# Will this change to a Trainium2 kernel pass its check?

The kernel runs 3 model parts in a row (pythia, phi, minicpm) on the 8 cores of one Trainium2 chip. It is written with Tile and Bass and kept as a source tree under src/, which a build step joins into one file. The check builds it, runs it in the instruction-level simulator with the race detector on, and compares the outputs with a reference. The source before the change passes.

## The change

~~~diff
--- a/src/common/buffers.py
+++ b/src/common/buffers.py
@@ -15,6 +15,6 @@
         self.mixT = self.place("mixT", [P, len(MIX), cfg.tokens])
     def open_hidden(self):
         self.hid = self.place("hid", [P, HIDDEN, self.cfg.tokens])
-    def wide(self, name, t):
-        return self.place(name, [P, WIDTH], at=t * WIDTH * 2)
+    def wide(self, name, i):
+        return self.place(name, [P, WIDTH], at=i * WIDTH * 2)
 
--- a/src/common/down.py
+++ b/src/common/down.py
@@ -1,13 +1,14 @@
 from src.common.dense import COLS, HIDDEN, MIX
 from src.common.evac import Evac
 from src.common.kit import P, WIDTH
-def down(kit, cfg, d, buf, weights, part):
+def down(kit, cfg, parts, buf, weights, order=range(WIDTH // COLS)):
     nc, evac = kit.nc, Evac(kit)
-    cols = cfg.columns(d)
     steps = [(buf.hid, j, j, P) for j in range(HIDDEN)] + [(buf.mixT, m, HIDDEN + m, n) for m, (_, n) in enumerate(MIX)]
-    for c in range(WIDTH // COLS):
-        bank = kit.arena.bank("mm", [P, COLS])
-        for i, (src, row, w, n) in enumerate(steps):
-            nc.tensor.matmul(bank[:], lhsT=src[:n, row, cols], rhs=weights[c][:n, w, :], start=i == 0, stop=i == len(steps) - 1)
-        evac.copy(part[:, c * COLS : (c + 1) * COLS], bank[:])
+    for c in order:
+        for d, part in parts.items():
+            bank = kit.arena.bank("mm", [P, COLS])
+            for i, (src, row, w, n) in enumerate(steps):
+                lhsT = src[:n, row, cfg.columns(d)]
+                nc.tensor.matmul(bank[:], lhsT=lhsT, rhs=weights[c][:n, w, :], start=i == 0, stop=i == len(steps) - 1)
+            evac.copy(part[:, c * COLS : (c + 1) * COLS], bank[:])
 
--- a/src/common/emit.py
+++ b/src/common/emit.py
@@ -1,7 +1,8 @@
+from src.common.exchange import LATE
 from src.common.kit import BF16, CORES, OWN, P, QUARTER
 def emit_rows(kit, y, landing, out):
     every = kit.arena.place(landing, [P, CORES, QUARTER], BF16)
-    kit.wire.gather(every[:], y)
+    kit.wire.gather(every[:], y, stream=LATE)
     rows = out.rearrange("(r t a) (q f) -> q t a r f", t=2, a=OWN, q=4)
     for q in range(4):
         for t in range(2):
--- a/src/common/exchange.py
+++ b/src/common/exchange.py
@@ -1,21 +1,18 @@
 from src.common.kit import CORES
 GROUP = [list(range(CORES))]
+LATE = "late"
 class Wire:
     def __init__(self, kit):
         self.kit = kit
-    def _cast(self, pairs, **pattern):
+    def _cast(self, pairs, stream=None, **pattern):
         tc, dsts = self.kit.tc, [d for d, _ in pairs]
-        with tc.collective(replica_groups=GROUP, shared_outs=dsts, sems=1) as cc:
+        with tc.collective(replica_groups=GROUP, shared_outs=dsts, sems=1, stream=stream) as cc:
             total = sum(cc.remote_dma_broadcast_einops(d, s, remote_sem=cc.sems[0], **pattern) for d, s in pairs)
             cc.wait_inc(cc.sems[0], total, acquire=dsts)
-    def scatter_tokens(self, dst, src):
-        self._cast([(dst, src)], rearrange="R (S a) c -> S (R a) c")
+    def scatter_tokens(self, dst, src, stream=None):
+        self._cast([(dst, src)], stream, rearrange="R (S a) c -> S (R a) c")
     def scatter(self, dst, src):
         self._cast([(dst, src)], rearrange="R p S f -> S p R f")
-    def gather_tokens(self, dst, src):
-        n = src.shape[1] // 2
-        pairs = [(dst[:, i : i + n], src[:, i : i + n]) for i in (0, n)]
-        self._cast(pairs, repeat="R p x m -> S p x R m")
-    def gather(self, dst, src):
-        self._cast([(dst, src)], repeat="R p f -> S p R f")
+    def gather(self, dst, src, stream=None):
+        self._cast([(dst, src)], stream, repeat="R p f -> S p R f")
 
--- a/src/common/layout.py
+++ b/src/common/layout.py
@@ -1,57 +1,86 @@
-RING = 93_952
 BANK_BYTES = 2048
-_A = RING
+_A, _B, _C, _D, _E = 0, 66_560, 117_760, 138_240, 158_720
+ARENA_BYTES = 196_096
+_UP = 10_240
+_DOWN = 13_312
 SBUF = {
-    "p_h_att": _A,
-    "p_h_mlp": _A + 20_480,
-    "p_x": _A + 40_960,
-    "p_qk": _A + 61_440,
-    "p_v": _A + 66_560,
-    "p_qkT": _A + 40_960,
-    "p_prob": _A + 49_152,
-    "p_probT": _A + 55_296,
-    "p_hid": _A + 69_120,
-    "p_mixT": _A + 79_360,
-    "p_part": _A,
-    "p_recv": _A + 20_480,
-    "p_resid0": _A + 61_440,
-    "p_resid1": _A + 64_000,
-    "p_y0": _A + 66_560,
-    "p_y1": _A + 67_840,
-    "p_bout": _A + 51_200,
-    "p_out0": _A + 51_200,
-    "p_out1": _A + 10_240,
-    "f_h": _A + 40_960,
-    "f_qk": _A,
-    "f_v": _A + 2_560,
-    "f_qkT": _A + 3_840,
-    "f_prob": _A + 20_480,
-    "f_probT": _A + 23_552,
-    "f_hid": _A + 69_120,
-    "f_mixT": _A + 79_360,
-    "f_part": _A + 51_200,
-    "f_recv": _A + 40_960,
-    "f_scaled": _A + 36_864,
-    "f_bout": _A + 36_864,
-    "f_resid": _A + 61_440,
-    "f_y": _A + 64_000,
-    "f_out": _A + 51_200,
+    "p_h_att": _A + 38_400,
+    "p_h_mlp": _C,
+    "p_x": _D,
+    "p_qk": _A + 58_880,
+    "p_v": _A + 64_000,
+    "p_qkT": _D,
+    "p_prob": _D + 8_192,
+    "p_probT": _D + 14_336,
+    "p_hid": _E,
+    "p_mixT": _E + 10_240,
+    "p_part": _E + 13_312,
+    "p_recv": _E + 23_552,
+    "p_resid0": _D + 10_240,
+    "p_resid1": _D + 12_800,
+    "p_bout": _D + 15_360,
+    "p_y0": _D + 17_920,
+    "p_y1": _D + 19_200,
+    "p_out0": _B + 51_200 - 10_240,
+    "p_out1": _B + 51_200 - 10_240,
+    "f_h_land": _C + 10_240,
+    "f_h": _D,
+    "f_scaled": _C + 10_240,
+    "f_qk": _E,
+    "f_v": _E + 2_560,
+    "f_qkT": _E + 3_840,
+    "f_prob": _C + 10_240,
+    "f_probT": _C + 13_312,
+    "f_hid": _E + 13_312,
+    "f_mixT": _E + 10_240,
+    "f_part": _E + 23_552,
+    "f_recv": _E,
+    "f_resid": _D + 10_240,
+    "f_bout": _D + 15_360,
+    "f_y": _D + 19_200,
+    "f_out": _E + 23_552,
     "m_latT": _A,
     "m_shares": _A,
+    **{f"p_wqkv{i}": _A + i * 9_600 for i in range(4)},
+    **{f"p_wup{i}": _B + i * _UP for i in range(5)},
+    **{f"p_wdown{i}": _A + i * _DOWN for i in range(5)},
+    **{f"f_wqkv{i}": _B + i * 9_600 for i in range(4)},
+    "f_wup0": _B + 38_400,
+    "f_wup1": _C,
+    **{f"f_wup{i + 2}": _A + i * _DOWN for i in range(3)},
+    **{f"f_wdown{i}": _A + (3 + i) * _DOWN for i in range(2)},
+    **{f"f_wdown{i + 2}": _B + i * _DOWN for i in range(3)},
+    "m_w_q": _C + 10_240,
+    "m_w_uk": _C + 29_440,
+    "m_lat0": _B + 39_936,
+    "m_rot0": _B + 48_128,
+    "m_w_kv": _B + 49_664,
+    **{f"m_lat{i + 1}": _B + i * _DOWN for i in range(3)},
+    **{f"m_rot{i + 1}": _B + i * _DOWN + 8_192 for i in range(3)},
+    "m_w_uv": _A + 3 * _DOWN,
+    "m_w_o": _A + 3 * _DOWN + 10_240,
+    "m_w_gate": _C,
+    "m_w_up": _A,
+    "m_w_down": _B,
 }
-def _stack(at, **sizes):
+def _stack(spans, **sizes):
+    spans = list(spans)
+    at, end = spans.pop(0)
     for name, size in sizes.items():
+        size = (size + 31) // 32 * 32
+        while at + size > end:
+            at, end = spans.pop(0)
         SBUF[f"m_{name}"] = at
-        at += (size + 31) // 32 * 32
-    return at
-ARENA_BYTES = _stack(
-    _A + 82_432,
-    x_send=1280, x_recv=1280, x_sum=320, mine=320, every=2560, rms_square=320, rms_scaled=320,
-    q_rows=320, q_send=960, q_every=960, q_rot=1280, rot_part=640, rot_out=320, key_out=32,
-    down=32, key=32, fresh=32, fresh_rows=2048, prob0=1280, prob1=1280, ctxT=640, mix=160, ukT=2560,
+        at += size
+_stack(
+    [(_E + 33_792, ARENA_BYTES), (_E + 18_432, _E + 23_552), (_E + 11_776, _E + 13_312), (_D + 12_800, _D + 15_360)],
+    x_recv=1280, x_sum=320, mine=320, q_rows=320, rot_part=640, rot_out=320, key_out=32, down=32, key=32, fresh=32,
+    every=2560, ukT=2560, ctxT=640, mix=160, fresh_rows=2048,
 )
+SBUF |= {"m_x_send": SBUF["m_fresh_rows"], "m_rms_square": SBUF["m_rot_part"], "m_rms_scaled": SBUF["m_rot_part"] + 320}
+SBUF |= {"m_q_every": SBUF["m_x_recv"], "m_q_rot": _D + 16_640, "m_q_send": _D + 15_360, "m_prob0": _C + 10_240 + 19_200, "m_prob1": _B + 38_400}
 _stack(
-    _A + 10_240,
+    [(_A + 10_240, _A + 36_864)],
     mix_every=1280, att=320, att_every=2560, middle=1280, late_square=2560, late_scaled=2560, h=1280,
     gate=1024, hid=512, share=1280, y=1280,
 )
--- a/src/common/stream.py
+++ b/src/common/stream.py
@@ -1,19 +1,9 @@
 from src.common.kit import BF16
-from src.common.layout import RING
 class Stream:
     def __init__(self, kit):
-        self.kit, self.pos = kit, 0
-    def tile(self, name, shape):
-        size = 2
-        for n in shape[1:]:
-            size *= n
-        size = (size + 31) // 32 * 32
-        if self.pos + size > RING:
-            self.pos = 0
-        at, self.pos = self.pos, self.pos + size
-        return self.kit.arena.place(name, shape, BF16, at=at)
+        self.kit = kit
     def load(self, name, shape, parts):
-        tile = self.tile(name, shape)
+        tile = self.kit.arena.place(name, shape, BF16)
         for view, src in parts:
             self.kit.nc.sync.dma_start(out=view(tile), in_=src)
         return tile
--- a/src/minicpm/plan.py
+++ b/src/minicpm/plan.py
@@ -19,8 +19,9 @@
         self.w_uv = self.kit.stream.load("m_w_uv", [P, LAT_CHUNKS, WIDTH], [(lambda t: t[:], src)])
     def out(self):
         self.w_o = self._rows("w_o", OWN_COLS)
+    def gate(self):
+        self.w_gate = self._rows("w_gate", OWN_HIDDEN)
     def mlp(self):
-        self.w_gate = self._rows("w_gate", OWN_HIDDEN)
         self.w_up = self._rows("w_up", OWN_HIDDEN)
         src = self.kit.ins["minicpm_w_down"].rearrange("(i p) n -> p i n", p=HID_TILE)
         self.w_down = self.kit.stream.load("m_w_down", [P, HID_TILES, WIDTH], [(lambda t: t[:HID_TILE], src)])
--- a/src/phi/enter.py
+++ b/src/phi/enter.py
@@ -1,13 +1,20 @@
-from src.common.kit import BF16, CHUNKS, CORES, P
+from src.common.kit import BF16, CHUNKS, CORES, P, QUARTER
 from src.common.spread import BLOCKS, normalize_owned, turn_owned
 from src.phi.config import CFG
 class Input:
     def __init__(self, kit, y, small):
         rows = normalize_owned(kit, y, CFG.eps)
         mine = turn_owned(kit, rows, small.g_a, small.b_a)
+        land = kit.arena.place("f_h_land", [P, CORES, QUARTER], BF16)
+        kit.wire.gather(land[:], mine[:])
         self.every = kit.arena.place("f_h", [P, CHUNKS, CFG.tokens], BF16)
-        tokens = self.every[:].rearrange("p x (r m) -> p x r m", r=CORES)
-        kit.wire.gather_tokens(tokens, mine[:].rearrange("p (x m) -> p x m", x=CHUNKS))
+        self._sort(kit, land)
+    def _sort(self, kit, land):
+        nc = kit.nc
+        src = land[:].rearrange("p r (x m) -> p x r m", x=CHUNKS)
+        dst = self.every[:].rearrange("p x (r m) -> p x r m", r=CORES)
+        for copy, part in ((nc.vector.tensor_copy, slice(0, 10)), (nc.scalar.copy, slice(10, 16)), (nc.gpsimd.tensor_copy, slice(16, 20))):
+            copy(out=dst[:, part], in_=src[:, part])
     def tile(self, t, k):
         return self.all(k)[:, t * P : (t + 1) * P]
     def all(self, k):
--- a/src/phi/finish.py
+++ b/src/phi/finish.py
@@ -1,17 +1,17 @@
 from src.common.down import down
 from src.common.emit import emit_rows
+from src.common.exchange import LATE
 from src.common.fold import fold, residual
 from src.common.kit import BF16, P, QUARTER
 from src.common.loads import load_out_bias
 from src.phi.config import CFG
 def output(kit, buf, weights, x):
     resid = residual(kit, "f_resid", load_out_bias(kit, CFG), x)
-    recv = []
-    for d in range(CFG.tiles):
-        part = buf.wide("part", d)
-        down(kit, CFG, d, buf, weights, part)
-        recv.append(buf.wide("recv", d))
-        kit.wire.scatter_tokens(recv[-1][:], part[:])
+    parts = {d: buf.wide("part", d) for d in range(CFG.tiles)}
+    down(kit, CFG, parts, buf, weights, order=(2, 3, 4, 0, 1))
+    recv = [buf.wide("recv", d) for d in parts]
+    for d, part in parts.items():
+        kit.wire.scatter_tokens(recv[d][:], part[:], stream=LATE)
     y = kit.arena.place("f_y", [P, QUARTER], BF16)
     fold(kit, recv, resid, y)
     return y
--- a/src/pythia/finish.py
+++ b/src/pythia/finish.py
@@ -1,5 +1,6 @@
 from src.common.down import down
 from src.common.emit import emit_rows
+from src.common.exchange import LATE
 from src.common.fold import fold, residual
 from src.common.kit import BF16, P, QUARTER
 from src.common.loads import load_out_bias
@@ -9,12 +10,14 @@
     bias = load_out_bias(kit, CFG)
     return [residual(kit, f"p_resid{half}", bias, own_rows(kit, half)[:]) for half in range(2)]
 def half_output(kit, buf, weights, resid, half):
-    recv = []
-    for d in (2 * half, 2 * half + 1):
-        part = buf.wide("part", d)
-        down(kit, CFG, d, buf, weights, part)
-        recv.append(buf.wide("recv", d))
-        kit.wire.scatter_tokens(recv[-1][:], part[:])
+    parts = {2 * half + u: buf.wide("part", u) for u in range(2)}
+    recv = [buf.wide("recv", u) for u in range(2)]
+    if half:
+        down(kit, CFG, parts, buf, weights)
+    for u, (d, part) in enumerate(parts.items()):
+        if not half:
+            down(kit, CFG, {d: part}, buf, weights)
+        kit.wire.scatter_tokens(recv[u][:], part[:], stream=LATE if half else None)
     y = kit.arena.place(f"p_y{half}", [P, QUARTER], BF16)
     fold(kit, recv, resid[half], y)
     return y
--- a/src/schedule.py
+++ b/src/schedule.py
@@ -39,10 +39,14 @@
     finish.emit_half(kit, y1, 1)
     m = Weights(kit)
     cache = Cache(kit)
-    for b in range(SEQS):
+    m.key_up()
+    m.query()
+    cache.load(0)
+    m.latent()
+    for b in range(1, SEQS):
         cache.load(b)
-    for load in (m.key_up, m.query, m.latent, m.value_up, m.out, m.mlp):
-        load()
+    m.value_up()
+    m.out()
     m_small = MiniSmall(kit, pool)
     send = m_enter.partial_columns(kit, f, f_down, y0)
     x = m_enter.Input(kit, send, m_small)
@@ -55,6 +59,8 @@
     attend = Attend(kit, cache, Fresh(kit, x, m.w_kv, m_small), q)
     for b in range(SEQS):
         attend.sequence(b)
+    m.gate()
+    m.mlp()
     mixed = mix.mix_heads(kit, attend.ctxT, m.w_uv)
     middle = mix.middle(kit, mixed, m.w_o, x.rows())
     hid = m_mlp.gated(kit, middle, m, m_small)
~~~

## Review

The diff rewrites the map in src/common/layout.py, moves load calls in src/schedule.py and adds a stream named late to some collectives. First question: in what order does src/schedule.py issue the loads, the exchanges and the halves, so that the new addresses can be set against lifetimes?

~~~text
$ cat -n src/schedule.py | sed -n '1,75p'
1	from src.common.buffers import Buffers
2	from src.common.evac import Evac
3	from src.common.loads import load_down, load_projections, load_up
4	from src.minicpm import enter as m_enter, finish as m_finish, mix, mlp as m_mlp, query
5	from src.minicpm.attend import Attend
6	from src.minicpm.cache import Cache
7	from src.minicpm.config import SEQS
8	from src.minicpm.fresh import Fresh
9	from src.minicpm.plan import Small as MiniSmall, Weights
10	from src.phi import enter, finish as phi_finish, heads as phi_heads, mlp as phi_mlp
11	from src.phi.config import CFG as PHI
12	from src.phi.plan import Small as PhiSmall
13	from src.pythia import finish, heads, mlp, norm
14	from src.pythia.config import CFG as PYTHIA
15	from src.pythia.plan import Small as PythiaSmall
16	def run(kit, pool):
17	    p = Buffers(kit, PYTHIA)
18	    rows = norm.load_rows(kit, p)
19	    p_small = PythiaSmall(kit, pool)
20	    w_qkv = load_projections(kit, PYTHIA)
21	    w_up = load_up(kit, PYTHIA)
22	    norm.both_norms(kit, p, rows, p_small)
23	    heads.projections(kit, p, w_qkv, p_small)
24	    w_down = load_down(kit, PYTHIA)
25	    heads.attend(kit, p)
26	    mlp.hidden_layer(kit, p, w_up, p_small)
27	    resid = finish.residuals(kit)
28	    y0 = finish.half_output(kit, p, w_down, resid, 0)
29	    f, f_small = Buffers(kit, PHI), PhiSmall(kit, pool)
30	    h = enter.Input(kit, y0, f_small)
31	    y1 = finish.half_output(kit, p, w_down, resid, 1)
32	    finish.emit_half(kit, y0, 0)
33	    f_qkv = load_projections(kit, PHI)
34	    f_up = load_up(kit, PHI)
35	    phi_heads.projections(kit, f, h, f_qkv, f_small)
36	    f_down = load_down(kit, PHI)
37	    phi_heads.attend(kit, f)
38	    phi_mlp.hidden_layer(kit, f, h, f_up, f_small)
39	    finish.emit_half(kit, y1, 1)
40	    m = Weights(kit)
41	    cache = Cache(kit)
42	    for b in range(SEQS):
43	        cache.load(b)
44	    for load in (m.key_up, m.query, m.latent, m.value_up, m.out, m.mlp):
45	        load()
46	    m_small = MiniSmall(kit, pool)
47	    send = m_enter.partial_columns(kit, f, f_down, y0)
48	    x = m_enter.Input(kit, send, m_small)
49	    out = phi_finish.output(kit, f, f_down, y0[:])
50	    evac = Evac(kit)
51	    for b in range(SEQS):
52	        cache.turn(b, evac)
53	    ukT = query.turn_key_up(kit, m.w_uk)
54	    q = query.queries(kit, x, m.w_q, ukT, m_small)
55	    attend = Attend(kit, cache, Fresh(kit, x, m.w_kv, m_small), q)
56	    for b in range(SEQS):
57	        attend.sequence(b)
58	    mixed = mix.mix_heads(kit, attend.ctxT, m.w_uv)
59	    middle = mix.middle(kit, mixed, m.w_o, x.rows())
60	    hid = m_mlp.gated(kit, middle, m, m_small)
61	    m_finish.finish(kit, m_mlp.share(kit, hid, m.w_down), middle)
62	    phi_finish.emit(kit, out)
~~~

src/schedule.py lines 28 to 61 show half 0, the phi entry, half 1, then phi and minicpm, with phi output at 49 between minicpm input and attention. Which code places each tile, and with which shape, for the names that the new map in src/common/layout.py moves?

~~~text
$ grep -rnE 'place\(|\.wide\(|stream\.load|_tile\(|def place|_rows\("' src
src/pythia/norm.py:8:        x = buf.wide("x", t)
src/pythia/norm.py:14:    buf.h_att = buf.place("h_att", [P, CHUNKS, CFG.tokens])
src/pythia/norm.py:15:    buf.h_mlp = buf.place("h_mlp", [P, CHUNKS, CFG.tokens])
src/pythia/finish.py:14:        part = buf.wide("part", d)
src/pythia/finish.py:16:        recv.append(buf.wide("recv", d))
src/pythia/finish.py:18:    y = kit.arena.place(f"p_y{half}", [P, QUARTER], BF16)
src/common/arena.py:8:    def place(self, name, shape, dtype, at=None):
src/common/spread.py:29:    scaled = kit.arena.place("f_scaled", [P, QUARTER], F32)
src/common/stream.py:14:        return self.kit.arena.place(name, shape, BF16, at=at)
src/common/fold.py:3:    out = kit.arena.place(name, [P, QUARTER], F32)
src/common/attention.py:11:        return self.kit.arena.place(f"{self.cfg.tag}_{name}", [P, width], BF16, at=at)
src/common/loads.py:11:        out.append(kit.stream.load(f"{cfg.tag}_wqkv{i}", [P, PIECE, 3 * OWN_ATT], parts))
src/common/loads.py:16:        kit.stream.load(f"{cfg.tag}_wup{i}", [P, CHUNKS, 256], [(lambda t: t[:], src[:, :, i * 256 : (i + 1) * 256])])
src/common/loads.py:28:        out.append(kit.stream.load(f"{cfg.tag}_wdown{c}", [P, HIDDEN + len(MIX), COLS], parts))
src/common/loads.py:43:    total = kit.arena.place(f"{cfg.tag}_bout", [P, QUARTER], F32)
src/common/emit.py:3:    every = kit.arena.place(landing, [P, CORES, QUARTER], BF16)
src/common/buffers.py:7:    def place(self, name, shape, dtype=BF16, at=0):
src/common/buffers.py:9:        return self.kit.arena.place(full, shape, dtype, at=SBUF[full] + at)
src/common/buffers.py:12:        self.qk = self.place("qk", [P, cfg.tiles, 2 * OWN_ATT])
src/common/buffers.py:13:        self.v = self.place("v", [P, cfg.tiles, OWN_ATT])
src/common/buffers.py:14:        self.qkT = self.place("qkT", [HEAD, 2 * HEADS, cfg.tokens])
src/common/buffers.py:15:        self.mixT = self.place("mixT", [P, len(MIX), cfg.tokens])
src/common/buffers.py:17:        self.hid = self.place("hid", [P, HIDDEN, self.cfg.tokens])
src/common/buffers.py:19:        return self.place(name, [P, WIDTH], at=t * WIDTH * 2)
src/phi/enter.py:8:        self.every = kit.arena.place("f_h", [P, CHUNKS, CFG.tokens], BF16)
src/phi/finish.py:11:        part = buf.wide("part", d)
src/phi/finish.py:13:        recv.append(buf.wide("recv", d))
src/phi/finish.py:15:    y = kit.arena.place("f_y", [P, QUARTER], BF16)
src/build.py:20:    return SRC.parent / (module.replace(".", "/") + ".py")
src/build.py:47:        self.prefix = "" if name == "src.main" else name.removeprefix("src.").replace(".", "_") + "__"
src/build.py:181:    def place(name):
src/build.py:186:                place(x)
src/build.py:191:            place(name)
src/build.py:195:        where.append((len(out), name.replace(".", "/") + ".py"))
src/minicpm/fresh.py:13:        down = kit.arena.place("m_down", [P, LAT_CHUNKS, SEQS], F32)
src/minicpm/fresh.py:15:        key = kit.arena.place("m_key", [ROT, SEQS], BF16)
src/minicpm/fresh.py:17:        self.latT = kit.arena.place("m_fresh", [P, LAT_CHUNKS, SEQS], BF16)
src/minicpm/fresh.py:20:        self.rows = kit.arena.place("m_fresh_rows", [1, SEQS, LATENT], BF16)
src/minicpm/mix.py:10:    mine = kit.arena.place("m_mix", [P, PAIRS * SEQS], BF16)
src/minicpm/mix.py:12:    every = kit.arena.place("m_mix_every", [P, CORES, PAIRS, SEQS], BF16)
(77 lines in all)
~~~

The list showed the places of pythia and phi tiles, but broke off inside src/minicpm/mix.py. Which minicpm tiles, placed at the stacked, gate, up, down, probability and query addresses of the new map, have which shapes?

~~~text
$ grep -rnE 'place\(|\.load\(|def |P, .*(F32|BF16)' src/minicpm
src/minicpm/fresh.py:6:    def __init__(self, kit, x, w_kv, small):
src/minicpm/fresh.py:13:        down = kit.arena.place("m_down", [P, LAT_CHUNKS, SEQS], F32)
src/minicpm/fresh.py:15:        key = kit.arena.place("m_key", [ROT, SEQS], BF16)
src/minicpm/fresh.py:17:        self.latT = kit.arena.place("m_fresh", [P, LAT_CHUNKS, SEQS], BF16)
src/minicpm/fresh.py:20:        self.rows = kit.arena.place("m_fresh_rows", [1, SEQS, LATENT], BF16)
src/minicpm/mix.py:3:def mix_heads(kit, ctxT, w_uv):
src/minicpm/mix.py:10:    mine = kit.arena.place("m_mix", [P, PAIRS * SEQS], BF16)
src/minicpm/mix.py:12:    every = kit.arena.place("m_mix_every", [P, CORES, PAIRS, SEQS], BF16)
src/minicpm/mix.py:15:def middle(kit, mix, w_o, rows):
src/minicpm/mix.py:23:    mine = kit.arena.place("m_att", [P, BANDS * TOKENS], BF16)
src/minicpm/mix.py:25:    every = kit.arena.place("m_att_every", [P, CORES, BANDS * TOKENS], BF16)
src/minicpm/mix.py:28:    out = kit.arena.place("m_middle", [P, CHUNKS, TOKENS], BF16)
src/minicpm/query.py:4:def turn_key_up(kit, w_uk):
src/minicpm/query.py:6:    out = kit.arena.place("m_ukT", [NOPE, OWN_HEADS, LAT_CHUNKS, P], BF16)
src/minicpm/query.py:13:def queries(kit, x, w_q, ukT, small):
src/minicpm/query.py:19:    rows = kit.arena.place("m_q_rows", [HEAD, OWN_HEADS, TOKENS], BF16)
src/minicpm/query.py:25:    send = kit.arena.place("m_q_send", [P, CORES, PARTS, SEQS, OWN_HEADS], BF16)
src/minicpm/query.py:32:    every = kit.arena.place("m_q_every", [P, CORES, PARTS, SEQS, OWN_HEADS], BF16)
src/minicpm/query.py:36:def rotate_columns(kit, rows, base, small, name):
src/minicpm/query.py:41:    part = kit.arena.place("m_rot_part", [P, n], F32)
src/minicpm/query.py:43:    out = kit.arena.place(name, [P, n], BF16)
src/minicpm/mlp.py:5:def gated(kit, x, w, small):
src/minicpm/mlp.py:7:    h = kit.arena.place("m_h", [P, CHUNKS, TOKENS], BF16)
src/minicpm/mlp.py:14:    gate = kit.arena.place("m_gate", [HID_TILE, HID_TILES, TOKENS], F32)
src/minicpm/mlp.py:16:    out = kit.arena.place("m_hid", [HID_TILE, HID_TILES, TOKENS], BF16)
src/minicpm/mlp.py:19:def spans():
src/minicpm/mlp.py:21:def share(kit, hid, w_down):
src/minicpm/mlp.py:30:    mine = kit.arena.place("m_share", [P, QUARTER], BF16)
src/minicpm/plan.py:5:    def __init__(self, kit):
src/minicpm/plan.py:7:    def _rows(self, name, cols, chunks=CHUNKS):
src/minicpm/plan.py:9:        return self.kit.stream.load(f"m_{name}", [P, chunks, cols], [(lambda t: t[:], src)])
src/minicpm/plan.py:10:    def key_up(self):
src/minicpm/plan.py:12:        self.w_uk = self.kit.stream.load("m_w_uk", [P, LAT_CHUNKS, OWN_HEADS * NOPE], [(lambda t: t[:], src)])
src/minicpm/plan.py:13:    def query(self):
src/minicpm/plan.py:15:    def latent(self):
src/minicpm/plan.py:17:    def value_up(self):
src/minicpm/plan.py:19:        self.w_uv = self.kit.stream.load("m_w_uv", [P, LAT_CHUNKS, WIDTH], [(lambda t: t[:], src)])
src/minicpm/plan.py:20:    def out(self):
src/minicpm/plan.py:22:    def mlp(self):
src/minicpm/plan.py:26:        self.w_down = self.kit.stream.load("m_w_down", [P, HID_TILES, WIDTH], [(lambda t: t[:HID_TILE], src)])
(83 lines in all)
~~~

The first list also pointed to the place method at src/common/arena.py line 8. How does the arena turn a name of the map into a tile, and does it hold an overlap back until earlier tiles are released?

~~~text
$ cat -n src/common/arena.py | sed -n '1,45p'
1	from src.common.kit import F32
2	from src.common.layout import BANK_BYTES, BANKS, SBUF
3	class Arena:
4	    def __init__(self, sbuf, psum):
5	        self.sbuf, self.psum = sbuf, psum
6	        self.turn = {}
7	        self.count = 0
8	    def place(self, name, shape, dtype, at=None):
9	        self.count += 1
10	        at = SBUF[name] if at is None else at
11	        return self.sbuf.tile(shape, dtype, name=name, tag=f"{name}_{self.count}", offset=at)
12	    def bank(self, role, shape, dtype=F32):
13	        self.count += 1
14	        banks = BANKS[role]
15	        turn = self.turn[role] = self.turn.get(role, -1) + 1
16	        return self.psum.tile(shape, dtype, name=role, tag=f"{role}_{self.count}", offset=banks[turn % len(banks)] * BANK_BYTES)
~~~

src/common/arena.py lines 8 to 11 give each tile a fixed offset and a tag with a count, with no overlap test there; src/minicpm/mlp.py line 14 gives m_gate as F32, and the shape question stays partly open. What does Tile do in lib/concourse with tiles at overlapping fixed offsets, and with the stream argument of a collective?

~~~text
$ grep -rnE 'overlap|[^_a-z]stream: |stream=|offset: .*None|def collective|release.*(last|older)' lib/concourse
(library or docs, not printed)
~~~

Those lines in lib/concourse showed stream parameters in tile_rust.pyi lines 119 and 141, not their semantics; that stays open. m_w_up starts at offset 0, and the last stack, with m_mix_every, m_h and m_gate, starts at 10,240 in the new map. What do the widths in src/minicpm/config.py make the sizes of m_w_gate, m_w_up and m_w_down?

~~~text
$ cat -n src/minicpm/config.py | sed -n '1,30p'
1	from src.common.kit import CORES, P
2	TOKENS = 32
3	SEQS = TOKENS // CORES
4	HEADS = 40
5	OWN_HEADS = HEADS // CORES
6	NOPE, ROT = 64, 32
7	HEAD = NOPE + ROT
8	LATENT = 256
9	LAT_CHUNKS = LATENT // P
10	PAST = 2048
11	BLOCKS = PAST // P
12	OWN_COLS = 320
13	BAND = 64
14	BANDS = OWN_COLS // BAND
15	OWN_HIDDEN = 800
16	HID_TILE = 100
17	HID_TILES = OWN_HIDDEN // HID_TILE
18	PAIRS = HEADS // 2
19	SCALE = 0.102062073
20	EPS = 1e-6
~~~

The minicpm list pointed to src/minicpm/mlp.py lines 5 to 30 for the readers of the three weights. In which order does that file place m_h, m_gate and m_hid and read the gate, up and down weights?

~~~text
$ cat -n src/minicpm/mlp.py | sed -n '1,35p'
1	from src.common.kit import ACT, BF16, CHUNKS, F32, P, QUARTER
2	from src.minicpm.config import HID_TILE, HID_TILES, TOKENS
3	from src.minicpm.enter import rms_columns
4	SPLIT = 512
5	def gated(kit, x, w, small):
6	    nc = kit.nc
7	    h = kit.arena.place("m_h", [P, CHUNKS, TOKENS], BF16)
8	    rms_columns(kit, h[:], x[:], small.g_m, TOKENS, "m_late")
9	    banks = [kit.arena.bank("m_hid", [HID_TILE, HID_TILES, TOKENS]) for _ in range(2)]
10	    for bank, weights in zip(banks, (w.w_gate, w.w_up)):
11	        for i in range(HID_TILES):
12	            for k in range(CHUNKS):
13	                nc.tensor.matmul(bank[:, i, :], lhsT=weights[:, k, i * HID_TILE : (i + 1) * HID_TILE], rhs=h[:, k, :], start=k == 0, stop=k == CHUNKS - 1)
14	    gate = kit.arena.place("m_gate", [HID_TILE, HID_TILES, TOKENS], F32)
15	    nc.scalar.activation(out=gate[:], in_=banks[0][:], func=ACT.Silu)
16	    out = kit.arena.place("m_hid", [HID_TILE, HID_TILES, TOKENS], BF16)
17	    nc.vector.tensor_mul(out[:], gate[:], banks[1][:])
18	    return out
19	def spans():
20	    return ((0, SPLIT), (SPLIT, QUARTER - SPLIT))
21	def share(kit, hid, w_down):
22	    nc = kit.nc
23	    acc = kit.arena.bank("m_out", [P, QUARTER])
24	    for q in range(4):
25	        for first, n in spans():
26	            out = acc[q * TOKENS : (q + 1) * TOKENS, first : first + n]
27	            cols = slice(q * QUARTER + first, q * QUARTER + first + n)
28	            for i in range(HID_TILES):
29	                nc.tensor.matmul(out, lhsT=hid[:, i, :], rhs=w_down[:HID_TILE, i, cols], start=i == 0, stop=i == HID_TILES - 1)
30	    mine = kit.arena.place("m_share", [P, QUARTER], BF16)
31	    nc.vector.tensor_copy(out=mine[:], in_=acc[:])
32	    return mine
~~~

With m_gate at 1,024 bytes and 8 tiles of 32 tokens in F32, src/minicpm/config.py gives m_w_up 800 columns per chunk, and src/minicpm/mlp.py lines 10 to 13 read it after m_h. The second stack lies inside it if the chunk count is near 20. What do the docs say about tiles whose fixed offsets overlap, and about an earlier tile still used after that?

~~~text
$ grep -rnE 'offset=|overlapping|[Rr]eleas|[Dd]eadlock|stream=' docs
(library or docs, not printed)
~~~

The minicpm list pointed to m_mix and m_mix_every in src/minicpm/mix.py lines 10 and 12. What writes and reads them there, and does m_middle, on which m_h rests, follow from m_mix_every?

~~~text
$ cat -n src/minicpm/mix.py | sed -n '1,35p'
1	from src.common.kit import ALU, BF16, CHUNKS, CORES, P
2	from src.minicpm.config import BAND, BANDS, LAT_CHUNKS, NOPE, PAIRS, SEQS, TOKENS
3	def mix_heads(kit, ctxT, w_uv):
4	    nc = kit.nc
5	    acc = kit.arena.bank("m_mix", [P, PAIRS, SEQS])
6	    for h in range(2 * PAIRS):
7	        out = acc[h % 2 * NOPE : (h % 2 + 1) * NOPE, h // 2, :]
8	        for c in range(LAT_CHUNKS):
9	            nc.tensor.matmul(out, lhsT=w_uv[:, c, h * NOPE : (h + 1) * NOPE], rhs=ctxT[:, :, c, h], start=c == 0, stop=c == LAT_CHUNKS - 1)
10	    mine = kit.arena.place("m_mix", [P, PAIRS * SEQS], BF16)
11	    nc.vector.tensor_copy(out=mine[:], in_=acc[:].rearrange("p i t -> p (i t)"))
12	    every = kit.arena.place("m_mix_every", [P, CORES, PAIRS, SEQS], BF16)
13	    kit.wire.gather(every[:].rearrange("p r i t -> p r (i t)"), mine[:])
14	    return every
15	def middle(kit, mix, w_o, rows):
16	    nc = kit.nc
17	    acc = kit.arena.bank("m_att", [P, BANDS, TOKENS])
18	    for m in range(BANDS):
19	        for half in range(2):
20	            out = acc[half * BAND : (half + 1) * BAND, m, :]
21	            for k in range(PAIRS):
22	                nc.tensor.matmul(out, lhsT=w_o[:, k, m * BAND : (m + 1) * BAND], rhs=mix[:, :, k, :], start=k == 0, stop=k == PAIRS - 1)
23	    mine = kit.arena.place("m_att", [P, BANDS * TOKENS], BF16)
24	    nc.vector.tensor_copy(out=mine[:], in_=acc[:].rearrange("p m t -> p (m t)"))
25	    every = kit.arena.place("m_att_every", [P, CORES, BANDS * TOKENS], BF16)
26	    kit.wire.gather(every[:], mine[:])
27	    bands = every[:].rearrange("p r (m s t) -> p (r m) s t", m=BANDS, t=SEQS)
28	    out = kit.arena.place("m_middle", [P, CHUNKS, TOKENS], BF16)
29	    view = out[:].rearrange("p k (s t) -> p k s t", t=SEQS)
30	    for half, engine in enumerate((nc.vector, nc.gpsimd)):
31	        mine = slice(half * BAND, (half + 1) * BAND)
32	        engine.tensor_add(view[mine], bands[mine, half::2], rows[mine])
33	    return out
~~~

src/minicpm/mix.py lines 12 to 33 carry m_mix_every through the attention output into the returned middle, which src/schedule.py line 60 passes to gated. The docs search pointed to trainium-docs/programming-models/02-tile.md lines 48 to 62 for overlapping offsets. Does the first write of an overlapping tile wait for later-issued readers of the tile written earlier?

~~~text
$ cat -n docs/trainium-docs/programming-models/02-tile.md | sed -n '44,96p'
(library or docs, not printed)
~~~

The list of minicpm loads showed one _rows method with a default chunk count in src/minicpm/plan.py line 7. Does it load m_w_up whole at the mapped address?

~~~text
$ cat -n src/minicpm/plan.py | sed -n '1,40p'
1	from src.common.columns import columns
2	from src.common.kit import ALU, BF16, CHUNKS, F32, P, WIDTH
3	from src.minicpm.config import HID_TILE, HID_TILES, LAT_CHUNKS, LATENT, OWN_COLS, OWN_HEADS, OWN_HIDDEN, ROT, HEAD, NOPE
4	class Weights:
5	    def __init__(self, kit):
6	        self.kit = kit
7	    def _rows(self, name, cols, chunks=CHUNKS):
8	        src = self.kit.ins[f"minicpm_{name}"].rearrange("(k c) n -> c k n", k=chunks)
9	        return self.kit.stream.load(f"m_{name}", [P, chunks, cols], [(lambda t: t[:], src)])
10	    def key_up(self):
11	        src = self.kit.ins["minicpm_w_uk"].rearrange("(k c) h e -> c k (h e)", c=P)
12	        self.w_uk = self.kit.stream.load("m_w_uk", [P, LAT_CHUNKS, OWN_HEADS * NOPE], [(lambda t: t[:], src)])
13	    def query(self):
14	        self.w_q = self._rows("w_q", OWN_HEADS * HEAD)
15	    def latent(self):
16	        self.w_kv = self._rows("w_kv", LATENT + ROT)
17	    def value_up(self):
18	        src = self.kit.ins["minicpm_w_uv"].rearrange("(k c) h e -> c k (h e)", c=P)
19	        self.w_uv = self.kit.stream.load("m_w_uv", [P, LAT_CHUNKS, WIDTH], [(lambda t: t[:], src)])
20	    def out(self):
21	        self.w_o = self._rows("w_o", OWN_COLS)
22	    def mlp(self):
23	        self.w_gate = self._rows("w_gate", OWN_HIDDEN)
24	        self.w_up = self._rows("w_up", OWN_HIDDEN)
25	        src = self.kit.ins["minicpm_w_down"].rearrange("(i p) n -> p i n", p=HID_TILE)
26	        self.w_down = self.kit.stream.load("m_w_down", [P, HID_TILES, WIDTH], [(lambda t: t[:HID_TILE], src)])
27	class Small:
28	    def __init__(self, kit, pool):
29	        nc, ins = kit.nc, kit.ins
30	        vectors = [(n, ins[f"minicpm_{n}"]) for n in ("g_a", "g_m", "g_c")] + [(n, ins[f"phi_{n}"]) for n in ("b_o", "b_down")]
31	        cols = columns(kit, "m_cols", vectors, pool)
32	        self.g_a, self.g_m, self.g_c = (cols[n] for n in ("g_a", "g_m", "g_c"))
33	        self.b_out = pool.tile([P, CHUNKS], F32, name="m_bout", tag="m_bout")
34	        nc.vector.tensor_add(self.b_out[:], cols["b_o"], cols["b_down"])
35	        self.cos, self.sin = self._angles(kit, pool)
36	    def _angles(self, kit, pool):
37	        nc, out = kit.nc, []
38	        for n in ("cos", "sin"):
39	            row = kit.tmp("m_row", [1, 4, 2, ROT // 2], BF16)
40	            src = kit.ins[f"minicpm_{n}"].unsqueeze(1).to_broadcast([1, P // 16, ROT // 2])
~~~

The width of m_w_up per partition also needs the number of chunks, which src/minicpm/plan.py takes by name. What are P, WIDTH, CHUNKS and QUARTER, and which pool serves the arena?

~~~text
$ grep -rnE 'CHUNKS\b.* = |^P\b.*=|WIDTH\b.* = |QUARTER\b.* = |Arena\(|sbuf_pool|tile_pool|ARENA_BYTES' src
src/main.py:30:        kit.arena = Arena(pool(tc.sbuf_pool, "arena"), pool(tc.psum_pool, "banks"))
src/main.py:31:        kit.small = pool(tc.sbuf_pool, "small")
src/main.py:32:        fixed = pool(tc.sbuf_pool, "fixed")
src/common/kit.py:7:P = 128
src/common/kit.py:9:WIDTH = 2560
src/common/kit.py:10:CHUNKS = WIDTH // P
src/common/kit.py:11:QUARTER = WIDTH // 4
src/common/layout.py:47:ARENA_BYTES = _stack(
src/minicpm/config.py:9:LAT_CHUNKS = LATENT // P
~~~

src/common/kit.py lines 7 to 10 give 2,560 / 128 = 20 chunks, and src/minicpm/plan.py lines 22 to 24 load m_w_up whole: 20 x 800 x 2 = 32,000 bytes. The page showed that a first write waits for the last use of earlier written tiles on its bytes. src/main.py line 30 gives the arena one SBUF pool, beside a PSUM pool. Does the build find the cycle?

## Verdict

1. The change replaces the weight ring, which ended below the other tiles at 93,952, by fixed addresses. Ring weights and stacked tiles then had separate bytes.
2. m_w_up now starts at 0 and holds 20 x 800 x 2 = 32,000 bytes (src/minicpm/config.py 15, src/common/kit.py 10, src/minicpm/plan.py 24). The new second stack starts at 10,240 with m_mix_every, 1,280 bytes, so bytes 10,240 to 11,520 are shared.
3. The new src/schedule.py issues m.mlp() before mix_heads, so m_w_up is written earlier.
4. The gather into m_mix_every (src/minicpm/mix.py 12-13) must wait for the last use of m_w_up, by the Tile rule for overlapping offsets; src/common/arena.py 8-11 uses those offsets.
5. That last use is the up matmuls of src/minicpm/mlp.py 10-13, which read m_h. m_h comes from middle, which comes from m_mix_every (src/minicpm/mix.py 15-33). The waits close a cycle: the build likely reports a deadlock. The same holds for m_att, at 11,520, and m_att_every, at 11,840.
6. Still open, not closed by lines read: the semaphores of the late stream, whose meaning was not read; the shared part and recv tiles of the pythia halves; the other overlaps of the new map. They weigh less, since the cycle of step 5 should stop the kernel before any run.

Forecast: deadlock.

## The check

~~~text
tile_stack_pythia_phi_minicpm_b.py: 44 modules, 1263 lines
E   concourse.bass_interp.DeadlockException: Deadlock detected!
E   Tile m_mix_every_3921 (needed by I-3922, InstRemoteDMABroadcastHostgenTriggerAnt from src/common/exchange.py:9) is waiting for a slot of tag 'm_mix_every_377' of pool 'arena' (bufs=1); live tiles on the bytes of that tag's free slots: m_w_up_3834.
E   If tiles on the same bytes must be live at the same time, give one of them other bytes, for example with offset= or a larger ring window.
Core 0 deadlocked waiting for tile slot m_mix_every_3921 (space=SB, bytes=163840, tag=Some("m_mix_every_377_arena_95")) in I-3922
(cores stuck: [0]; every core's waits and its program are in check.log)
1 failed
~~~

## Finding the cause

The check confirmed the cycle: m_mix_every waits for m_w_up. The bytes above m_w_up, from 32,000, and between m_w_down and offset 117,760 could hold the late stack. Which tiles in src/minicpm carry the remaining late names, and with which shapes?

~~~text
$ grep -rnE '_square|_scaled|m_shares|m_latT|"m_y"|m_lat\{|m_rot\{|m_prob|m_ctxT|def rows|m_mine|m_every|m_x_' src/minicpm
src/minicpm/enter.py:19:    send = kit.arena.place("m_x_send", [P, CORES, CHUNKS, SEQS], BF16)
src/minicpm/enter.py:27:        recv = kit.arena.place("m_x_recv", [P, CORES, CHUNKS * SEQS], BF16)
src/minicpm/enter.py:29:        total = kit.arena.place("m_x_sum", [P, CHUNKS, SEQS], F32)
src/minicpm/enter.py:32:        self.mine = kit.arena.place("m_mine", [P, 2, CHUNKS, SEQS], BF16)
src/minicpm/enter.py:36:        self.every = kit.arena.place("m_every", [P, CORES, 2, CHUNKS, SEQS], BF16)
src/minicpm/enter.py:42:    def rows(self):
src/minicpm/enter.py:48:    square = kit.arena.place(f"{at}_square", shape, F32)
src/minicpm/enter.py:53:    scaled = kit.arena.place(f"{at}_scaled", shape, F32)
src/minicpm/finish.py:6:    every = kit.arena.place("m_shares", [P, CORES, QUARTER], BF16)
src/minicpm/finish.py:16:    y = kit.arena.place("m_y", [P, QUARTER], BF16)
src/minicpm/cache.py:16:        at = SBUF["m_latT"] + b * (LAT_CHUNKS * PAST + BLOCKS // FOUR * P) * 2
src/minicpm/cache.py:17:        latT = kit.arena.place("m_latT", [P, LAT_CHUNKS, PAST], BF16, at=at)
src/minicpm/attend.py:9:        self.ctxT = kit.arena.place("m_ctxT", [P, SEQS, LAT_CHUNKS, HEADS], BF16)
src/minicpm/attend.py:65:        prob = kit.arena.place(f"m_prob{b % 2}", [P, 2, HALF * HEADS], BF16)
~~~

The diff showed the new map only as a hunk. Which exact lines of src/common/layout.py now hold the late stack, and are the offsets those of the printed hunk?

~~~text
$ cat -n src/common/layout.py | sed -n '38,95p'
38	    "f_resid": _D + 10_240,
39	    "f_bout": _D + 15_360,
40	    "f_y": _D + 19_200,
41	    "f_out": _E + 23_552,
42	    "m_latT": _A,
43	    "m_shares": _A,
44	    **{f"p_wqkv{i}": _A + i * 9_600 for i in range(4)},
45	    **{f"p_wup{i}": _B + i * _UP for i in range(5)},
46	    **{f"p_wdown{i}": _A + i * _DOWN for i in range(5)},
47	    **{f"f_wqkv{i}": _B + i * 9_600 for i in range(4)},
48	    "f_wup0": _B + 38_400,
49	    "f_wup1": _C,
50	    **{f"f_wup{i + 2}": _A + i * _DOWN for i in range(3)},
51	    **{f"f_wdown{i}": _A + (3 + i) * _DOWN for i in range(2)},
52	    **{f"f_wdown{i + 2}": _B + i * _DOWN for i in range(3)},
53	    "m_w_q": _C + 10_240,
54	    "m_w_uk": _C + 29_440,
55	    "m_lat0": _B + 39_936,
56	    "m_rot0": _B + 48_128,
57	    "m_w_kv": _B + 49_664,
58	    **{f"m_lat{i + 1}": _B + i * _DOWN for i in range(3)},
59	    **{f"m_rot{i + 1}": _B + i * _DOWN + 8_192 for i in range(3)},
60	    "m_w_uv": _A + 3 * _DOWN,
61	    "m_w_o": _A + 3 * _DOWN + 10_240,
62	    "m_w_gate": _C,
63	    "m_w_up": _A,
64	    "m_w_down": _B,
65	}
66	def _stack(spans, **sizes):
67	    spans = list(spans)
68	    at, end = spans.pop(0)
69	    for name, size in sizes.items():
70	        size = (size + 31) // 32 * 32
71	        while at + size > end:
72	            at, end = spans.pop(0)
73	        SBUF[f"m_{name}"] = at
74	        at += size
75	_stack(
76	    [(_E + 33_792, ARENA_BYTES), (_E + 18_432, _E + 23_552), (_E + 11_776, _E + 13_312), (_D + 12_800, _D + 15_360)],
77	    x_recv=1280, x_sum=320, mine=320, q_rows=320, rot_part=640, rot_out=320, key_out=32, down=32, key=32, fresh=32,
78	    every=2560, ukT=2560, ctxT=640, mix=160, fresh_rows=2048,
79	)
80	SBUF |= {"m_x_send": SBUF["m_fresh_rows"], "m_rms_square": SBUF["m_rot_part"], "m_rms_scaled": SBUF["m_rot_part"] + 320}
81	SBUF |= {"m_q_every": SBUF["m_x_recv"], "m_q_rot": _D + 16_640, "m_q_send": _D + 15_360, "m_prob0": _C + 10_240 + 19_200, "m_prob1": _B + 38_400}
82	_stack(
83	    [(_A + 10_240, _A + 36_864)],
84	    mix_every=1280, att=320, att_every=2560, middle=1280, late_square=2560, late_scaled=2560, h=1280,
85	    gate=1024, hid=512, share=1280, y=1280,
86	)
87	BANKS = {
88	    "mm": (0, 1, 2, 3),
89	    "turn": (6, 7),
90	    "score": (4, 5),
91	    "probT": (6,),
92	    "mix": (7,),
93	    "fold": (4,),
94	    "stat": (6,),
95	    "m_acc": (4,),
~~~

src/schedule.py calls the finish of minicpm after the share. Which tiles does src/minicpm/finish.py keep live beside the late stack?

~~~text
$ cat -n src/minicpm/finish.py | sed -n '1,40p'
1	from src.common.kit import BF16, CORES, P, QUARTER
2	from src.minicpm.config import TOKENS
3	from src.minicpm.mlp import spans
4	def finish(kit, mine, x):
5	    nc, ident = kit.nc, kit.consts.ident
6	    every = kit.arena.place("m_shares", [P, CORES, QUARTER], BF16)
7	    kit.wire.gather(every[:], mine[:])
8	    acc = kit.arena.bank("m_sum", [P, QUARTER])
9	    for first, n in spans():
10	        for r in range(CORES):
11	            nc.tensor.matmul(acc[:, first : first + n], lhsT=ident[:], rhs=every[:, r, first : first + n], start=r == 0, stop=r == CORES - 1)
12	    for k in range(QUARTER * 4 // P):
13	        q, j = k // 5, k % 5
14	        out = acc[q * TOKENS : (q + 1) * TOKENS, j * P : (j + 1) * P]
15	        nc.tensor.matmul(out, lhsT=x[:, k, :], rhs=ident[:], start=False, stop=True, skip_group_check=True)
16	    y = kit.arena.place("m_y", [P, QUARTER], BF16)
17	    nc.vector.tensor_copy(out=y[:], in_=acc[:])
18	    rows = kit.outs[2].rearrange("t (q f) -> q t f", q=4)
19	    for q in range(4):
20	        nc.sync.dma_start(out=rows[q], in_=y[q * TOKENS : (q + 1) * TOKENS, :])
~~~

The lines showed the late stack in the span 10,240 to 36,864, where m_w_up also lies up to 32,000, and m_shares at 0, placed after the up matmuls. The weights end at 32,000, 62,976 and 107,520. Does the kernel pass once the stack uses the gaps after those three ends?

The message names m_mix_every waiting for a slot while m_w_up is live on its bytes. src/common/layout.py line 63 puts m_w_up at 0, where its 20 x 800 x 2 bytes end at 32,000; line 83 starts the late stack at 10,240. m.mlp() in src/schedule.py writes m_w_up before mix_heads places m_mix_every, and src/minicpm/mlp.py lines 10 to 13 read m_w_up only with m_h, which follows from m_mix_every through middle. The slot therefore waits for readers that wait for the slot. The change set it off by moving the late stack from 93,952 + 10,240 to 10,240. Gaps lie at 32,000 to 39,936 before m_w_uv, at 107,520 to 117,760 between m_w_down and m_w_gate, and at 62,976 to 66,560 after m_w_o.

~~~diff
--- a/src/common/layout.py
+++ b/src/common/layout.py
@@ -80,7 +80,7 @@
 SBUF |= {"m_x_send": SBUF["m_fresh_rows"], "m_rms_square": SBUF["m_rot_part"], "m_rms_scaled": SBUF["m_rot_part"] + 320}
 SBUF |= {"m_q_every": SBUF["m_x_recv"], "m_q_rot": _D + 16_640, "m_q_send": _D + 15_360, "m_prob0": _C + 10_240 + 19_200, "m_prob1": _B + 38_400}
 _stack(
-    [(_A + 10_240, _A + 36_864)],
+    [(_A + 32_000, _A + 39_936), (_B + 40_960, _C), (_A + 62_976, _B)],
     mix_every=1280, att=320, att_every=2560, middle=1280, late_square=2560, late_scaled=2560, h=1280,
     gate=1024, hid=512, share=1280, y=1280,
 )
~~~

The stack likely fits: 5,440 bytes up to m_middle in the first gap, m_late_square to m_share in 9,216 bytes of the second, m_y in the third. The build likely finds no cycle and the kernel passes. The late stream and the other overlaps remain the unread risk.

~~~text
tile_stack_pythia_phi_minicpm_b.py: 44 modules, 1263 lines
Relative error of output 0 in the simulator: 3.958e-03
Relative error of output 1 in the simulator: 5.832e-03
Relative error of output 2 in the simulator: 7.488e-03
1 passed
~~~

## Why

In the changed src/common/layout.py, m_w_up holds bytes 0 to 32,000, and the late stack starts at 10,240 with m_mix_every. src/schedule.py issues m.mlp(), which loads m_w_up, before mix_heads. The matmuls of src/minicpm/mlp.py lines 10 to 13 read m_w_up together with m_h, which follows from m_mix_every through middle. So m_mix_every waited for the last use of a tile whose readers waited for m_mix_every. The scheduler's message at the build names m_mix_every waiting while m_w_up is live. Moving only the late stack, to spans starting at 32,000, 107,520 and 62,976, made the check pass. In these runs, m_mix_every on bytes of m_w_up, already loaded and still to be read, failed; on separate bytes, as in the source before the change and the version that passed, it held.

Read before the verdict: src/schedule.py:1-75, src/common/arena.py:1-45, src/minicpm/config.py:1-30, src/minicpm/mlp.py:1-35, src/minicpm/mix.py:1-35, docs/trainium-docs/programming-models/02-tile.md:44-96, src/minicpm/plan.py:1-40.
